# Will this change to a Trainium2 kernel pass its check?

The kernel runs 3 model parts in a row (wan, longf, mobilellm) on the 8 cores of one Trainium2 chip. It is written with Tile and Bass and kept as a source tree under src/, which a build step joins into one file. The check builds it, runs it in the instruction-level simulator with the race detector on, and compares the outputs with a reference. The source before the change passes.

## The change

~~~diff
--- a/src/common/exchange.py
+++ b/src/common/exchange.py
@@ -78,6 +78,17 @@
                 engine.wait_ge(t.line.sent, t.leave)
             engine.clobber_nop([engine.lower_ap(s if _is_ap(s) else s[:]) for s in srcs])
             engine.nop().then_inc(gone, 1)
+    def clear(self, tiles):
+        cleared = self.local("cleared")
+        with self.tc.tile_critical(done={(cleared, 1): tiles}):
+            for t in tiles:
+                last = self.nc.gpsimd.memset(t[:], 0.0)
+            last.then_inc(cleared, 1)
+            self.nc.gpsimd.wait_ge(cleared, 1)
+    def hello(self, arena):
+        dst, src = arena.next("hello"), arena.next("hello")
+        self.nc.gpsimd.memset(src[:], 0.0)
+        return self.swap("hello", dst, src)
     def swap(self, name, dst, src, line=None):
         return self.post(name, lambda r: [Send(r ^ 1, dst[:], src[:])], [dst], [src], line=line)
     def pair_lines(self, n):
--- a/src/longf/qkv.py
+++ b/src/longf/qkv.py
@@ -4,10 +4,8 @@
 from src.longf.config import KT, OWN, SCALE, T, TILE
 RING = (0, 1, 2, 3)
 def halo_buffers(ctx):
-    a, nc = ctx.arena, ctx.nc
-    ctx.l_k_in, ctx.l_v_in = ([a.next(n) for _ in range(2)] for n in ("l_k_in", "l_v_in"))
-    for t in (*ctx.l_k_in, *ctx.l_v_in):
-        nc.gpsimd.memset(t[:], 0.0)
+    ctx.l_k_in, ctx.l_v_in = ([ctx.arena.next(n) for _ in range(2)] for n in ("l_k_in", "l_v_in"))
+    ctx.net.clear([*ctx.l_k_in, *ctx.l_v_in])
 def _halo(ctx, name, own, dst):
     def table(r):
         g, s = divmod(r, 2)
--- a/src/mobilellm/layer.py
+++ b/src/mobilellm/layer.py
@@ -12,8 +12,7 @@
     yield
 def clear_first(ctx):
     ctx.m_kv_in = [ctx.arena.next("m_kv_in") for _ in range(3)]
-    for t in ctx.m_kv_in:
-        ctx.nc.gpsimd.memset(t[:], 0.0)
+    ctx.net.clear(ctx.m_kv_in)
 def clear_shares(ctx):
     ctx.nc.gpsimd.memset(ctx.arena["m_both"][:], 0.0)
 def send_third(ctx, c):
--- a/src/schedule.py
+++ b/src/schedule.py
@@ -20,6 +20,7 @@
 from src.wan import layer as wan
 from src.wan import output as wan_output
 from src.wan import plan as wan_plan
+from src.wan import start as wan_start
 def run(tc, ins, outs, sbuf, psum):
     nc = tc.nc
     stages = wan_plan.STAGES + longf_plan.STAGES + mobilellm_plan.STAGES
@@ -28,6 +29,7 @@
     ctx.net, ctx.tables = Net(tc), Tables(nc)
     holds = [nc.dram_tensor(f"y{i}_hold", shape, BF16) for i, shape in enumerate(([1024, 1536], [640, 768]))]
     with tc.manual_schedule():
+        wan_start.tokens(ctx)
         ctx.rank = nc.partition_id()
         ctx.stream = Stream(tc, arena, wan_plan.loads(ins, ctx.rank) + longf_plan.loads(ins) + mobilellm_plan.loads(ins), "w_up.4")
         ctx.consts = consts.Consts(ctx)
--- a/src/wan/layer.py
+++ b/src/wan/layer.py
@@ -2,31 +2,24 @@
 from src.wan import attention, cross, ffn, ln1, mod, proj, reduce, source, start
 from src.wan.config import HEADS, T
 from src.wan.proj import TURN
-def begin(ctx, clear_first, fetch_more):
-    a = ctx.arena
+def begin(ctx):
     start.inputs(ctx)
     mod.activate(ctx)
-    clear_first(ctx)
-    ctx.stream.ahead(3)
+    ctx.stream.ahead(2)
+    ctx.net.hello(ctx.arena)
     start.vectors(ctx)
-    ctx.stream.ahead(4)
-    start.source_vectors(ctx)
-    start.memory_rows(ctx)
-    ctx.stream.ahead(3)
-    start.more_vectors(ctx)
-    fetch_more()
     ctx.consts.cast()
     mod.condition(ctx)
-    res = [a.next("x0h") for _ in range(2)]
     for t in range(2):
         ln1.stats(ctx, t)
-    ln1.normalize(ctx, 0)
-    drain(mod.own_part(ctx, ["w_mod_a"]))
-    ln1.normalize(ctx, 1)
+    norm, own = [ln1.normalize(ctx, t) for t in range(2)], mod.own_part(ctx, ["w_mod_a"])
+    play((norm[0], 1), (norm[1], 1), (own, None))
+    ctx.stream.hold(ctx.net, ctx.mod_sent[2])
+    ctx.stream.ahead(3)
+    play((norm[0], None), (norm[1], None))
     start.products(ctx)
     drain(mod.land(ctx, 0, ctx.nc.tensor))
     ln1.modulate(ctx)
-    return res
 def after_keys(ctx, res):
     start.rotary(ctx)
     yield
@@ -35,7 +28,7 @@
         yield
     start.source_products(ctx)
     yield
-def keys(ctx):
+def keys(ctx, fetch_more):
     a, nc, vec = ctx.arena, ctx.nc, ctx.vecs["early"]
     sq, sums = a.next("sq"), []
     def done(j, xg):
@@ -45,6 +38,13 @@
     yield from proj.heads(ctx, "w_k", lambda k: a["hT"][:, :, k, :], lambda i: vec.col("g_kn", i), lambda i: a["bg"][:, 6 + i:7 + i],
                           lambda i: vec.col("b_k", i), sq, done)
     t = proj.post_key_sums(ctx, "kstat", sq, "kstat", "kstat_in")
+    ctx.stream.hold(ctx.net, t)
+    ctx.stream.ahead(2)
+    start.memory_rows(ctx)
+    start.source_vectors(ctx)
+    ctx.stream.ahead(3)
+    start.more_vectors(ctx)
+    fetch_more()
     yield
     rk = a.next("rk")
     proj.key_scale(ctx, "kstat", t, "kstat", "kstat_in", rk)
@@ -53,10 +53,11 @@
         nc.vector.tensor_mul(a["k_own"][:, 2 * j:2 * j + 2, :], sums[j][:], wide)
     ctx.k_sent = ctx.net.gather("k", *ctx.k_in, a["k_own"])
     yield
-def values(ctx):
+def values(ctx, clear_first):
     a = ctx.arena
     yield from proj.values(ctx, "w_v", lambda t, k: a["hT"][:, t, k, :], a["v_own"])
     ctx.v_sent = ctx.net.gather("v", *ctx.v_in, a["v_own"])
+    clear_first(ctx)
     yield
 def queries(ctx):
     a, nc, vec = ctx.arena, ctx.nc, ctx.vecs["early"]
@@ -82,8 +83,9 @@
 def run(ctx, clear_first, fetch_more, prepare, half_done):
     a, net, nc = ctx.arena, ctx.net, ctx.nc
     ctx.k_in, ctx.v_in, ctx.sums = [a.next("k_in") for _ in range(3)], [a.next("v_in") for _ in range(3)], {}
-    res = begin(ctx, clear_first, fetch_more)
-    k, v, small = keys(ctx), values(ctx), after_keys(ctx, res)
+    res = [a.next("x0h") for _ in range(2)]
+    begin(ctx)
+    k, v, small = keys(ctx, fetch_more), values(ctx, clear_first), after_keys(ctx, res)
     play((k, 1), (small, 1), (k, HEADS + 1), (small, 1), (v, 2), (k, None), (v, None), (small, 1), (queries(ctx), None), (small, None))
     ctx.stream.hold(net, ctx.arrivals[-1])
     drain(mod.own_part(ctx, ["w_mod_b.0", "w_mod_b.1"]), source_positions(ctx))
--- a/src/wan/ln1.py
+++ b/src/wan/ln1.py
@@ -5,15 +5,17 @@
 from src.wan.mod import mod
 RING = (4, 5, 6, 7)
 def stats(ctx, t):
-    row_stats(ctx, ctx.arena["mv"][:, t, :], ctx.arena["bn"][:, t], ctx.arena["x_rows"][:, t, :], EPS)
+    row_stats(ctx, ctx.arena["mv"][:, t, :], ctx.arena["bn"][:, t], ctx.arena[f"x_rows{t}"][:], EPS)
 def normalize(ctx, t):
     nc, a = ctx.nc, ctx.arena
-    x, n, mv, nT = a["x_rows"], a["n_rows"], a["mv"], a["nT"]
-    nc.vector.tensor_scalar(n[:, t, :], x[:, t, :], mv[:, t, 0:1], mv[:, t, 1:2], op0=ALU.subtract, op1=ALU.mult)
-    rows_to_cols(ctx, RING, n[:, t], KT, lambda k0, m, ps: nc.vector.tensor_copy(nT[:, t, k0:k0 + m, :], ps[:, :, :]), 6)
+    x, n, mv, nT = a[f"x_rows{t}"], a["n_rows"], a["mv"], a["nT"]
+    nc.vector.tensor_scalar(n[:, t, :], x[:], mv[:, t, 0:1], mv[:, t, 1:2], op0=ALU.subtract, op1=ALU.mult)
+    yield
+    rows_to_cols(ctx, RING, n[:, t], KT, lambda k0, m, ps: (nc.scalar.copy if k0 else nc.vector.tensor_copy)(nT[:, t, k0:k0 + m, :], ps[:, :, :]), 6)
+    yield
 def residual(ctx, t, half_res):
     nc = ctx.nc
-    rows_to_cols(ctx, RING, ctx.arena["x_rows"][:, t], KT, lambda k0, m, ps: nc.scalar.mul(half_res[:, k0:k0 + m, :], ps[:, :, :], 0.5), 6)
+    rows_to_cols(ctx, RING, ctx.arena[f"x_rows{t}"], KT, lambda k0, m, ps: nc.scalar.mul(half_res[:, k0:k0 + m, :], ps[:, :, :], 0.5), 6)
 def modulate(ctx):
     nc, a = ctx.nc, ctx.arena
     nT, h, plus = a["nT"], a["hT"], a["mod_plus"]
--- a/src/wan/plan.py
+++ b/src/wan/plan.py
@@ -16,7 +16,7 @@
         Buf("mod_own", (128, 6), F32, s, "w_att", copies=2), Buf("mod_rows", (6, 128), F32, s, "w_att", copies=2),
         Buf("mods_rows", (48, 128), F32, s, "w_att", copies=2), Buf("mods", (128, 72), F32, s, "w_down"),
         Buf("mod_plus", (128, 2, KT), F32, s, "w_up"), Buf("mod_bias", (128, 3, KT), F32, s, "w_down"),
-        Buf("x_rows", (128, 2, 1536), BF16, s, "w_q"), Buf("n_rows", (128, 2, 1536), BF16, s, "w_mod"),
+        *(Buf(f"x_rows{t}", (128, 1536), BF16, s, "w_q") for t in range(2)), Buf("hello", (1, 8), F32, s, "m_out", copies=2), Buf("n_rows", (128, 2, 1536), BF16, s, "w_mod"),
         Buf("bn", (128, 2, 3, 6), F32, s, s), Buf("mv", (128, 2, 2), F32, s, s),
         Buf("nT", (128, 2, KT, 128), BF16, s, "w_mod"),
         Buf("mem_rows", (128, 2, 1536), BF16, s, "w_mem"), Buf("memT", (128, KT, MEM), BF16, "w_q", "w_mem"),
--- a/src/wan/start.py
+++ b/src/wan/start.py
@@ -3,11 +3,13 @@
 from src.common.vectors import Vectors
 from src.wan.config import KT
 RING = (4, 5, 6, 7)
+def tokens(ctx):
+    for t in range(2):
+        x = ctx.arena[f"x_rows{t}"]
+        fetch(ctx, ctx.nc.sync, f"x{t}", [(x[:], ctx.ins["wan_x"][128 * t:128 * t + 128, :])], [x])
 def inputs(ctx):
     nc, a, ins = ctx.nc, ctx.arena, ctx.ins
     fetch(ctx, nc.scalar, "cond", [(a["cond_rows"][:], ins["wan_cond"].rearrange("o (t p) -> (o t) p", p=128))], [a["cond_rows"]])
-    x = a["x_rows"]
-    fetch(ctx, nc.scalar, "x", [(x[:, t, :], ins["wan_x"][128 * t:128 * t + 128, :]) for t in range(2)], [x])
     ctx.vecs["b_mod"] = Vectors(ctx, "b_", [("b_mod", ins["wan_b_mod"])], nc.scalar)
 def vectors(ctx):
     ctx.vecs["early"] = Vectors(ctx, "e_", [(n, ctx.ins["wan_" + n]) for n in ("b_q", "b_k", "g_qn", "g_kn")], ctx.nc.scalar)
~~~

## Review

The diff adds Net.clear and Net.hello to src/common/exchange.py, with a new tile_critical, a local semaphore and a swap whose result is dropped. This look asks how post and local set up semaphores, waits and the done table on which these two new functions rest.

~~~text
$ cat -n src/common/exchange.py | sed -n '1,80p'
1	from dataclasses import dataclass
2	from concourse.replica_groups import get_cc_xor_peer_info
3	N_ARMS = 128
4	RANKS = 8
5	@dataclass
6	class Send:
7	    to: int
8	    out: object
9	    src: object
10	    engines: int = 16
11	    def count(self, rank):
12	        return min(self.engines, 16 if (self.to ^ rank) < 4 else 8)
13	@dataclass
14	class Line:
15	    recv: object
16	    sent: object
17	    arrived: int = 0
18	    left: int = 0
19	@dataclass
20	class Transfer:
21	    line: Line
22	    arrive: int
23	    leave: int
24	    dsts: list
25	    srcs: list
26	def _mask(full, n):
27	    bits = [b for b in range(16) if full >> b & 1][:n]
28	    return sum(1 << b for b in bits)
29	class Net:
30	    def __init__(self, tc):
31	        self.tc, self.nc, self.open, self.shared = tc, tc.nc, {}, {}
32	        self.lines, self.turn, self.pairs = 0, 0, [[], []]
33	    def _peer(self, arm, rank, to, n):
34	        p = get_cc_xor_peer_info(arm.logical, rank ^ to, node_id_4=arm.node_id_4)
35	        return dict(pid=p.peer_pid, routing_id=p.peer_routing_id, dma_engine_mask=_mask(p.peer_dma_mask, n))
36	    def local(self, name):
37	        if name not in self.shared:
38	            self.shared[name] = self.tc.alloc_semaphore("net_" + name)
39	        return self.shared[name]
40	    def line(self, name):
41	        self.lines += 1
42	        return Line(*(self.tc.alloc_semaphore(f"{name}{self.lines}_{end}", fresh=True) for end in ("recv", "sent")))
43	    def post(self, name, table, dsts, srcs, after=None, line=None):
44	        nc = self.nc
45	        sends = {r: table(r) for r in range(RANKS)}
46	        arrive = {r: sum(s.count(q) for q in sends for s in sends[q] if s.to == r) for r in range(RANKS)}
47	        leave = {r: sum(s.count(r) for s in sends[r]) for r in range(RANKS)}
48	        line = line or self.line(name)
49	        all_in, all_out = max(arrive.values()), max(leave.values())
50	        line.arrived, line.left = line.arrived + all_in, line.left + all_out
51	        t = Transfer(line, line.arrived, line.left, dsts, srcs)
52	        posted = self.local("posted")
53	        with self.tc.tile_critical(done={(posted, 1): srcs + dsts}):
54	            if after is not None:
55	                nc.gpsimd.wait_ge(after.line.recv, after.arrive)
56	            for arm in nc.gpsimd.switch_core_id(n=N_ARMS):
57	                r = arm.logical % RANKS
58	                for s in sends[r]:
59	                    nc.gpsimd.remote_dma(s.out, s.src, remote_sem=line.recv, local_sem=line.sent, **self._peer(arm, r, s.to, s.count(r)))
60	                for sem, short in ((line.recv, all_in - arrive[r]), (line.sent, all_out - leave[r])):
61	                    if short:
62	                        nc.gpsimd.sem_inc(sem, short)
63	            nc.gpsimd.nop().then_inc(posted, 1)
64	        self.open[name] = t
65	        return t
66	    def land(self, t, engine):
67	        here = self.local(f"here_{engine.engine.name}")
68	        with self.tc.tile_critical(done={(here, 1): t.dsts}):
69	            engine.wait_ge(t.line.recv, t.arrive)
70	            engine.clobber_nop([engine.lower_ap(d if _is_ap(d) else d[:]) for d in t.dsts])
71	            engine.nop().then_inc(here, 1)
72	        t.dsts = []
73	    def retire(self, engine, *names):
74	        ts = [self.open.pop(name) for name in names]
75	        srcs, gone = [s for t in ts for s in t.srcs], self.local(f"gone_{engine.engine.name}")
76	        with self.tc.tile_critical(done={(gone, 1): srcs}):
77	            for t in ts:
78	                engine.wait_ge(t.line.sent, t.leave)
79	            engine.clobber_nop([engine.lower_ap(s if _is_ap(s) else s[:]) for s in srcs])
80	            engine.nop().then_inc(gone, 1)
~~~

Lines 43-65 show post leaves the transfer in net.open and counts recv and sent, while local reuses one semaphore per name, so both clear calls share cleared. The diff also edits src/schedule.py; this look asks where the open table is used at the run's start and end.

~~~text
$ cat -n src/schedule.py | sed -n '1,70p'
1	from src.common import consts
2	from src.common.arena import Arena, Banks
3	from src.common.context import Ctx
4	from src.common.exchange import Net
5	from src.common.order import chain
6	from src.common.rank0 import store
7	from src.common.stream import Stream, ring_bufs
8	from src.common.tables import Tables
9	from src.common.types import BF16
10	from src.longf import handover as longf_handover
11	from src.longf import layer as longf
12	from src.longf import output as longf_output
13	from src.longf import plan as longf_plan
14	from src.longf import qkv as longf_qkv
15	from src.longf import start as longf_start
16	from src.mobilellm import handover as mobilellm_handover
17	from src.mobilellm import layer as mobilellm
18	from src.mobilellm import plan as mobilellm_plan
19	from src.mobilellm import start as mobilellm_start
20	from src.wan import layer as wan
21	from src.wan import output as wan_output
22	from src.wan import plan as wan_plan
23	def run(tc, ins, outs, sbuf, psum):
24	    nc = tc.nc
25	    stages = wan_plan.STAGES + longf_plan.STAGES + mobilellm_plan.STAGES
26	    arena = Arena(sbuf, [*ring_bufs(stages, "w_cross"), *consts.bufs(stages), *wan_plan.bufs(), *longf_plan.bufs(stages[0]), *mobilellm_plan.bufs(stages[0])], stages)
27	    ctx = Ctx(nc, tc, ins, outs, arena, Banks(psum))
28	    ctx.net, ctx.tables = Net(tc), Tables(nc)
29	    holds = [nc.dram_tensor(f"y{i}_hold", shape, BF16) for i, shape in enumerate(([1024, 1536], [640, 768]))]
30	    with tc.manual_schedule():
31	        ctx.rank = nc.partition_id()
32	        ctx.stream = Stream(tc, arena, wan_plan.loads(ins, ctx.rank) + longf_plan.loads(ins) + mobilellm_plan.loads(ins), "w_up.4")
33	        ctx.consts = consts.Consts(ctx)
34	        handed = []
35	        rest = wan.run(ctx, lambda c: (longf_qkv.halo_buffers(c), mobilellm.clear_first(c)), lambda: (longf_start.fetches(ctx), mobilellm_start.fetches(ctx)),
36	                chain(longf.prepare(ctx), mobilellm.prepare(ctx)), lambda: handed.append(longf_handover.send(ctx)))
37	        mobilellm.clear_shares(ctx)
38	        longf.run(ctx, handed[0], chain(rest, wan_output.rows(ctx)), lambda: handed.append(mobilellm_handover.send_columns(ctx)))
39	        longf_output.rows(ctx)
40	        rows = mobilellm_handover.send_rows(ctx)
41	        h = mobilellm_handover.columns(ctx, handed[1])
42	        held = wan_output.send(ctx, holds[0]), longf_output.send(ctx, holds[1])
43	        def stores():
44	            ctx.stream.ahead(99)
45	            for i, t in enumerate(held):
46	                ctx.net.land(t, nc.sync)
47	                store(ctx, outs[i][:, :], holds[i][:, :])
48	        mobilellm.run(ctx, h, rows, stores)
49	        mobilellm.store_rows(ctx)
50	    ctx.net.retire(nc.sync, *list(ctx.net.open))
~~~

Line 50 of src/schedule.py retires each transfer left open, so hello is waited on its sent count there; landing of hello was not shown. The diff changes stream holds and ahead counts; this look asks where hold, ahead, mod_sent, x_rows and the definitions of post_key_sums and fetch stand over src.

~~~text
$ grep -rnE '\.hold\(|\.ahead\(|def (hold|ahead|fetch|post_key_sums|gather|own_part|drain|play|alloc)|mod_sent|x_rows|cleared|hello|l_k_in|m_kv_in' src
src/wan/proj.py:34:def post_key_sums(ctx, name, sq, stat, stat_in):
src/wan/layer.py:10:    ctx.stream.ahead(3)
src/wan/layer.py:12:    ctx.stream.ahead(4)
src/wan/layer.py:15:    ctx.stream.ahead(3)
src/wan/layer.py:88:    ctx.stream.hold(net, ctx.arrivals[-1])
src/wan/start.py:9:    x = a["x_rows"]
src/wan/plan.py:19:        Buf("x_rows", (128, 2, 1536), BF16, s, "w_q"), Buf("n_rows", (128, 2, 1536), BF16, s, "w_mod"),
src/wan/mod.py:17:def own_part(ctx, slots):
src/wan/mod.py:33:    ctx.mod_sent = n, dst, ctx.net.post(f"mod{n}", lambda r: [Send(q, dst[n * r:n * r + n, :], rows[0:n], 8) for q in range(RANKS)], [dst], [rows])
src/wan/mod.py:36:    nc, a, (n, rows, t) = ctx.nc, ctx.arena, ctx.mod_sent
src/wan/ln1.py:8:    row_stats(ctx, ctx.arena["mv"][:, t, :], ctx.arena["bn"][:, t], ctx.arena["x_rows"][:, t, :], EPS)
src/wan/ln1.py:11:    x, n, mv, nT = a["x_rows"], a["n_rows"], a["mv"], a["nT"]
src/wan/ln1.py:16:    rows_to_cols(ctx, RING, ctx.arena["x_rows"][:, t], KT, lambda k0, m, ps: nc.scalar.mul(half_res[:, k0:k0 + m, :], ps[:, :, :], 0.5), 6)
src/mobilellm/layer.py:14:    ctx.m_kv_in = [ctx.arena.next("m_kv_in") for _ in range(3)]
src/mobilellm/layer.py:15:    for t in ctx.m_kv_in:
src/mobilellm/layer.py:47:    drain(attention.attend(ctx, [a["m_kv"], *ctx.m_kv_in]))
src/mobilellm/start.py:7:def fetches(ctx):
src/mobilellm/plan.py:18:        Buf("m_kv", (128, KV_WIDTH), BF16, "w_up", "m_att"), Buf("m_kv_in", (128, KV_WIDTH), BF16, start, "m_att", copies=3),
src/mobilellm/qkv.py:45:        return [Send(2 * to + s, ctx.m_kv_in[(to ^ g) - 1][:], kv[:]) for to in (3, 2, 1) if to > g]
src/mobilellm/qkv.py:46:    ctx.m_sent = ctx.net.post("m_kv", table, list(ctx.m_kv_in), [kv])
src/schedule.py:44:            ctx.stream.ahead(99)
src/common/stream.py:27:    def ahead(self, n=1):
src/common/stream.py:34:    def hold(self, net, t):
src/common/stream.py:41:            self.ahead()
src/common/order.py:1:def drain(*stages):
src/common/order.py:8:def play(*steps):
src/common/exchange.py:89:    def gather(self, name, near, far, hop, src):
src/common/fetch.py:1:def fetch(ctx, engine, name, pairs, tiles):
src/longf/start.py:7:def fetches(ctx):
src/longf/plan.py:13:        Buf("l_k_in", (128, 3, T), BF16, start, "l_att", copies=2), Buf("l_v_in", (TILE, 2, 384), BF16, start, "l_att", copies=2),
src/longf/attention.py:9:    q, k, v, mask, k_in, v_in = a["l_q"], a["l_k"], a["l_v"], a["l_mask"], ctx.l_k_in, ctx.l_v_in
src/longf/qkv.py:8:    ctx.l_k_in, ctx.l_v_in = ([a.next(n) for _ in range(2)] for n in ("l_k_in", "l_v_in"))
src/longf/qkv.py:9:    for t in (*ctx.l_k_in, *ctx.l_v_in):
src/longf/qkv.py:33:    ctx.halo_k = _halo(ctx, "l_k", k, ctx.l_k_in)
~~~

Line 32 of src/schedule.py builds the Stream with the loads, and the diff moves stream.ahead and adds two stream.hold calls, on the mod and kstat transfers. This look asks what hold waits on, on which engine, and what state ahead leaves behind.

~~~text
$ cat -n src/common/stream.py | sed -n '1,60p'
1	from src.common.arena import Buf
2	from src.common.types import BF16
3	SLOT = 4608
4	SLOTS, MORE = 10, 3
5	def ring_bufs(stages, more_from):
6	    return [Buf("ring", (128, SLOT), BF16, stages[0], stages[-1], copies=SLOTS), Buf("ring_more", (128, SLOT), BF16, more_from, stages[-1], copies=MORE)]
7	class Load:
8	    def __init__(self, name, *parts):
9	        self.name, self.parts = name, parts
10	    def issue(self, tc, slot, sem):
11	        with tc.tile_critical(done={(sem, 16 * len(self.parts)): [slot]}):
12	            for where, cols, src in self.parts:
13	                dst = view(slot, *where)
14	                tc.nc.sync.dma_start(out=dst if cols is None else dst[:, :, cols], in_=src).then_inc(sem, 16)
15	class Stream:
16	    def __init__(self, tc, arena, loads, grow_at):
17	        self.tc, self.arena, self.loads = tc, arena, list(loads)
18	        self.issued, self.slots = 0, {}
19	        self.sems = [tc.alloc_semaphore(f"ring{i}") for i in range(SLOTS + MORE)]
20	        self.order, turn = [], 0
21	        names = [load.name for load in self.loads]
22	        for n in range(len(names)):
23	            at = n - names.index(grow_at)
24	            joined = at >= 0 and at % (SLOTS + MORE) < MORE
25	            self.order.append(SLOTS + at % (SLOTS + MORE) if joined else turn % SLOTS)
26	            turn += not joined
27	    def ahead(self, n=1):
28	        for _ in range(min(n, len(self.loads) - self.issued)):
29	            load, place = self.loads[self.issued], self.order[self.issued]
30	            slot = self.arena.next("ring" if place < SLOTS else "ring_more")
31	            load.issue(self.tc, slot, self.sems[place])
32	            self.issued += 1
33	            self.slots[load.name] = slot
34	    def hold(self, net, t):
35	        here = net.local("held")
36	        with self.tc.tile_critical(done={(here, 1): []}):
37	            self.tc.nc.sync.wait_ge(t.line.recv, t.arrive)
38	            self.tc.nc.sync.nop().then_inc(here, 1)
39	    def get(self, name, off=0, parts=128, shape=None):
40	        while name not in self.slots:
41	            self.ahead()
42	        return view(self.slots[name], off, parts, shape)
43	def view(slot, off, parts, shape):
44	    n = 1
45	    for d in shape:
46	        n *= d
47	    assert off + n <= SLOT, (off, shape)
48	    flat = slot[0:parts, off:off + n]
49	    return flat if len(shape) == 1 else flat.rearrange("p (a b) -> p a b", a=shape[0])
50	def tall(src, cols):
51	    return src.rearrange("(k p) n -> p k n", p=128)[:, :, cols]
~~~

Lines 34-38 of src/common/stream.py show hold waits on sync for a line's recv and then issues a nop that increments held; the hello name was not in the old src. Both clear calls share cleared, which the diff waits at 1 each time. This look asks where the library defines tile_critical, alloc_semaphore and the semaphore race.

~~~text
$ grep -rnE 'tile_critical|def alloc_semaphore|fresh|semaphore race|SemaphoreRace|semaphore_race|sem_race|done=' lib/concourse
(library or docs, not printed)
~~~

The grep pointed to tile_critical at lib/concourse/tile_rust.pyi:849, alloc_semaphore at 734 and SemaphoreRace in lib/concourse/race_detector.pyi:42. The diff's clear waits cleared at 1 inside its critical on both calls. What do the lines from 849 say of counts and waits inside a critical?

~~~text
$ cat -n lib/concourse/tile_rust.pyi | sed -n '845,922p'
(library or docs, not printed)
~~~

Lines 849-855 gave the signature of tile_critical with done as pairs of semaphore and count to tiles, and did not show whether a wait inside is rebased on the second use. What is written in docs of done=, counts and waits in a critical?

~~~text
$ grep -rnE 'done=|tile_critical|semaphore race|SemaphoreRace|cumulative|increments? (can|that|may)' docs
(library or docs, not printed)
~~~

The grep pointed to docs/trainium-docs/programming-models/02-tile.md lines 118-160, which state that done values count from a section's entry. That leaves open whether a wait written in the section body is rebased too. What do lines 116-172 say about waits in the body, and about sections that share a semaphore?

~~~text
$ cat -n docs/trainium-docs/programming-models/02-tile.md | sed -n '116,172p'
(library or docs, not printed)
~~~

Line 157 answers that Tile keeps counting a semaphore listed in done= until the context closes and raises the body's own wait_ge by what had been counted when the section began, so clear's wait at 1 is rebased at its second use. Open: hello's recv (src/common/exchange.py:42, 59) has no land in the diff. What do lines 173-200 require of an arriving send that nobody awaits?

~~~text
$ cat -n docs/trainium-docs/programming-models/02-tile.md | sed -n '173,200p'
(library or docs, not printed)
~~~

Lines 173-180 showed no rule for an arrival that nobody awaits; item 7 wants increments from other cores ordered with a handshake in the body, because such increments are not held back until the earlier section's count is complete. Line 42 of src/common/exchange.py takes recv with fresh=True, which the earlier grep placed at lib/concourse/tile_rust.pyi:734. What does the library say happens to a fresh semaphore at context close?

~~~text
$ cat -n lib/concourse/tile_rust.pyi | sed -n '730,775p'
(library or docs, not printed)
~~~

Lines 734-747 answer that a semaphore from alloc_semaphore, fresh or not, is cleared and given back at the close of the context, unless a call of free_semaphores in a critical section has already done so. The diff gives hello's recv no waiter through land or hold, and schedule.py line 50 waits on sent. Do the docs say how the race detector treats a clear, or a missing wait, against another core's increments?

~~~text
$ grep -rnE '[Ss]emaphore.*(clear|increment).*(race|order|close|end)|[Rr]ace detector|remote_sem|recv.*(wait|arriv)' docs
(library or docs, not printed)
~~~

Those lines did not show the detector's rule for a clear against another core's increments, so it stays open. In the diff hello goes through swap and begin drops its Transfer. Which transfers in src does some line land, wait on by recv or retire, and which lines issue on sync, where the new holds stand?

~~~text
$ grep -rnE '\.land\(|\.retire\(|\.post\(|\.swap\(|\.gather\(|\.recv|nc\.sync|after=|\.open\b|all_engine_barrier' src
src/wan/proj.py:39:    return ctx.net.swap(name, a[stat_in], a[stat])
src/wan/proj.py:42:    ctx.net.land(t, nc.vector)
src/wan/proj.py:44:    ctx.net.retire(nc.vector, name)
src/wan/proj.py:52:    return ctx.net.swap(name, stat_in, stat)
src/wan/proj.py:55:    ctx.net.land(t, nc.vector)
src/wan/proj.py:57:    ctx.net.retire(nc.vector, name)
src/wan/cross.py:35:    ctx.sums[t] = ctx.net.swap(f"cq{t}", stat_in, stat)
src/wan/output.py:19:    return ctx.net.post("y0", table, [hold[:, :]], [src])
src/wan/layer.py:27:    drain(mod.land(ctx, 0, ctx.nc.tensor))
src/wan/layer.py:54:    ctx.k_sent = ctx.net.gather("k", *ctx.k_in, a["k_own"])
src/wan/layer.py:59:    ctx.v_sent = ctx.net.gather("v", *ctx.v_in, a["v_own"])
src/wan/layer.py:76:    yield from mod.land(ctx, 24, ctx.nc.tensor)
src/wan/layer.py:80:    ctx.net.retire(ctx.nc.vector, "source")
src/wan/layer.py:94:        net.land(t, nc.tensor)
src/wan/layer.py:103:        net.land(t, nc.tensor)
src/wan/layer.py:106:    net.retire(nc.tensor, "k_near", "k_far", "k_hop", "v_near", "v_far", "v_hop")
src/wan/start.py:17:    ctx.vecs["source"] = Vectors(ctx, "s_", [(n, ctx.ins["wan_" + n]) for n in ("b_ck", "g_ckn", "g_cqn")], ctx.nc.sync)
src/wan/start.py:20:    ctx.vecs["wan"] = Vectors(ctx, "w_", [(n, ctx.ins["wan_" + n]) for n in names], ctx.nc.sync)
src/wan/start.py:42:    fetch(ctx, ctx.nc.sync, "mem", [(rows[:], ctx.ins["wan_mem"].rearrange("(t p) d -> p t d", p=128))], [rows])
src/wan/source.py:40:    return ctx.net.post("source", table, [ck, cv, sums], [a["ck_part"], a["cv_part"], a["ck_sum"]])
src/wan/source.py:43:    ctx.net.land(sent, nc.vector)
src/wan/mod.py:33:    ctx.mod_sent = n, dst, ctx.net.post(f"mod{n}", lambda r: [Send(q, dst[n * r:n * r + n, :], rows[0:n], 8) for q in range(RANKS)], [dst], [rows])
src/wan/mod.py:37:    ctx.net.land(t, engine)
src/wan/mod.py:44:    ctx.net.retire(nc.vector, f"mod{n}")
src/mobilellm/handover.py:15:    return ctx.net.post("m_in", table, [dst], [blocks])
src/mobilellm/handover.py:19:    ctx.net.land(sent, nc.scalar)
src/mobilellm/handover.py:44:    return ctx.net.post("m_rows", table, [dst], [src])
src/mobilellm/layer.py:26:    ctx.m_rows_sent.append(ctx.net.post(f"y2{c}", table, [hold], [y]))
src/mobilellm/layer.py:32:    ctx.m_share_sent = ctx.net.post("y2share", table, [both], [share])
src/mobilellm/layer.py:35:    ctx.net.land(ctx.m_share_sent, nc.vector)
src/mobilellm/layer.py:38:        ctx.net.land(t, ctx.nc.sync)
src/mobilellm/layer.py:45:    net.land(ctx.m_sent, nc.tensor)
src/mobilellm/layer.py:46:    net.retire(nc.tensor, "m_in", "m_rows")
src/mobilellm/layer.py:48:    net.retire(nc.tensor, "m_kv")
src/mobilellm/layer.py:49:    net.land(rows_sent, nc.vector)
src/mobilellm/start.py:9:    ctx.vecs["mobilellm"] = Vectors(ctx, "m_", [(n, ins["mobilellm_" + n]) for n in ("g_a", "g_m")], nc.sync)
src/mobilellm/start.py:10:    fetch(ctx, nc.sync, "m_cs", [(a["m_cs"][:, i, :], ins["mobilellm_" + n][:, :]) for i, n in enumerate(("cos", "sin"))], [a["m_cs"]])
src/mobilellm/start.py:17:    fetch(ctx, nc.sync, "m_edge", [(edge[:], src[bass.ds(ctx.rank, 1), :, :].rearrange("o p c -> (o p) c"))], [edge])
src/mobilellm/qkv.py:46:    ctx.m_sent = ctx.net.post("m_kv", table, list(ctx.m_kv_in), [kv])
src/schedule.py:46:                ctx.net.land(t, nc.sync)
(72 lines in all)
~~~

The grep shows lands for many transfers and was cut at 40 of 72 lines, so it is not a complete list; it shows Vectors and fetches on sync, some of which the diff places behind the holds. Cleared's rebased count is closed. Memory placement and the detector's exact rule stay open. Does the check report hello's recv, cleared at close without a wait?

## Verdict

1. The change splits x_rows, moves both clears behind the v gather, adds two stream holds on sync, and posts a hello swap in begin.
2. Clear: both sections share cleared. Tile's page says a body's own wait_ge on a semaphore listed in done= is raised by what had been counted at the section's entry, so the second wait at 1 cannot be met by the first increment. GpSimd passes only after the last memset. The w_mod_b part (layer.py:89) is posted later to all ranks (mod.py:33), before the longf run (schedule.py:38), so early halo writes look unlikely.
3. Holds: stream.py:34-38 waits on sync for recv of mod and kstat. Sync then carries loads, Vectors and fetches; get (stream.py:39-42) issues missing loads in the order of the load list, so a wait cycle is unlikely, though not every reader was traced.
4. Memory: hello adds two small tiles and x_rows keeps its total; placement was not read, so this stays open with low weight.
5. Hello: post (exchange.py:43-65) lets the peer increment a fresh recv. In the lines read, land, hold and post with after= wait on recv, and none of them is given hello; begin drops its Transfer. schedule.py:50 retires it, but retire (73-80) waits on sent, this core's own outgoing half. The docstring of alloc_semaphore has the semaphore cleared at the close of the context, unless free_semaphores, called in a critical section, did it before, so the peer's increment has no wait ordering it before that clear. This weighs most: likely a semaphore race.

Forecast: semaphore race.

## The check

~~~text
tile_stack_wan_longf_mobilellm.py: 49 modules, 1960 lines
E   concourse.bass_interp.WorkerRaceCondition: Worker process crashed during simulation: 2 (exit code 1), 4 (exit code 1), 7 (exit code 1), 8 (exit code 1)
E   Worker 2 raised bass_rust.SemaphoreRace: Pool (I-33682) clears semaphore 119:hello1_recv from 16 to 0 but is not ordered after these increments of it, which may then land after it:
E     core 0 (I-179) (incremented it to 16)
E   (The other workers' errors are in this exception's `raised`, and on stderr.)
1 failed
~~~

## Finding the cause

The answer is yes: Pool clears hello1_recv at 16 without order after the increment of core 0. This look asks how the check's log names other races or crashes, so that the cure covers each of them.

~~~text
$ grep -rnE 'Race|clears semaphore|incremented it|raised |uninitialized|deadlock' check.log
29:bass_rust.SemaphoreRace: Pool (I-33682) clears semaphore 119:hello1_recv from 16 to 0 but is not ordered after these increments of it, which may then land after it:
44:bass_rust.SemaphoreRace: Pool (I-33682) clears semaphore 119:hello1_recv from 16 to 0 but is not ordered after these increments of it, which may then land after it:
59:bass_rust.SemaphoreRace: Pool (I-33682) clears semaphore 119:hello1_recv from 16 to 0 but is not ordered after these increments of it, which may then land after it:
74:bass_rust.SemaphoreRace: Pool (I-33682) clears semaphore 119:hello1_recv from 16 to 0 but is not ordered after these increments of it, which may then land after it:
89:E   concourse.bass_interp.WorkerRaceCondition: Worker process crashed during simulation: 2 (exit code 1), 4 (exit code 1), 7 (exit code 1), 8 (exit code 1)
90:E   Worker 2 raised bass_rust.SemaphoreRace: Pool (I-33682) clears semaphore 119:hello1_recv from 16 to 0 but is not ordered after these increments of it, which may then land after it:
91:E     core 0 (I-179) (incremented it to 16)
~~~

The post in src/common/exchange.py stores each transfer in net.open, and hello is a name the change added to the source. This look asks which lines in src now name hello, and whether some line lands it or reads its tile.

~~~text
$ grep -rnE hello src
src/wan/layer.py:9:    ctx.net.hello(ctx.arena)
src/wan/plan.py:19:        *(Buf(f"x_rows{t}", (128, 1536), BF16, s, "w_q") for t in range(2)), Buf("hello", (1, 8), F32, s, "m_out", copies=2), Buf("n_rows", (128, 2, 1536), BF16, s, "w_mod"),
src/common/exchange.py:88:    def hello(self, arena):
src/common/exchange.py:89:        dst, src = arena.next("hello"), arena.next("hello")
src/common/exchange.py:91:        return self.swap("hello", dst, src)
~~~

The tile hello lives from the first stage to m_out by the plan in the diff, and a land would name its dst once more. This look asks how src/common/arena.py, imported at src/schedule.py line 2, places a tile, and what happens to it after its last stage.

~~~text
$ cat -n src/common/arena.py | sed -n '1,70p'
1	from dataclasses import dataclass
2	from concourse import mybir
3	BANK = 2048
4	LIMIT = 212_800
5	@dataclass(frozen=True)
6	class Buf:
7	    name: str
8	    shape: tuple
9	    dtype: object
10	    first: str
11	    last: str
12	    copies: int = 1
13	    @property
14	    def slot_bytes(self):
15	        n = 1
16	        for d in self.shape[1:]:
17	            n *= d
18	        return -(-n * mybir.dt.size(self.dtype) // 32) * 32
19	    @property
20	    def bytes(self):
21	        return self.slot_bytes * self.copies
22	def place(bufs, stages):
23	    at = {s: i for i, s in enumerate(stages)}
24	    span = {b.name: (at[b.first], at[b.last]) for b in bufs}
25	    long = lambda b: 1 + span[b.name][1] - span[b.name][0]
26	    for key in (lambda b: -b.bytes * long(b), lambda b: -b.bytes * long(b) ** 2, lambda b: -b.bytes * long(b) ** 0.5,
27	                lambda b: (-long(b), -b.bytes), lambda b: -b.bytes, lambda b: (span[b.name][0], -b.bytes)):
28	        placed, lost = _lowest(sorted(bufs, key=key), span)
29	        if not lost:
30	            return placed
31	    raise AssertionError(f"SBUF plan: no room for {lost}")
32	def _lowest(bufs, span):
33	    placed = {}
34	    for b in bufs:
35	        lo, hi = span[b.name]
36	        assert lo <= hi, b.name
37	        taken = sorted((placed[o.name], placed[o.name] + o.bytes) for o in bufs
38	                       if o.name in placed and span[o.name][0] <= hi and lo <= span[o.name][1])
39	        off = 0
40	        for a, z in taken:
41	            if off + b.bytes <= a:
42	                break
43	            off = max(off, z)
44	        if off + b.bytes > LIMIT:
45	            return placed, b.name
46	        placed[b.name] = off
47	    return placed, None
48	class Arena:
49	    def __init__(self, pool, bufs, stages):
50	        self.pool, self.bufs = pool, {b.name: b for b in bufs}
51	        assert len(self.bufs) == len(bufs), "two buffers of one name"
52	        self.offsets, self.made, self.turn = place(bufs, stages), {}, {}
53	    def __getitem__(self, name):
54	        if name not in self.made:
55	            self.made[name] = self.next(name)
56	        return self.made[name]
57	    def next(self, name):
58	        b = self.bufs[name]
59	        turn = self.turn[name] = self.turn.get(name, -1) + 1
60	        off = self.offsets[name] + b.slot_bytes * (turn % b.copies)
61	        return self.pool.tile(list(b.shape), b.dtype, name=f"{name}_{turn}", offset=off)
62	class Banks:
63	    def __init__(self, pool):
64	        self.pool, self.turn, self.count = pool, {}, 0
65	    def take(self, ring, shape, dtype):
66	        turn = self.turn[ring] = self.turn.get(ring, -1) + 1
67	        self.count += 1
68	        bank = ring[turn % len(ring)]
69	        return self.pool.tile(list(shape), dtype, name=f"ps{self.count}", offset=bank * BANK)
~~~

Those lines show pool.tile at fixed offsets per life span. Lines 88, 89 and 91 of src/common/exchange.py and line 9 of src/wan/layer.py are the only lines that name hello beyond its plan entry, and none lands it. This look asks whether m_out is the last stage.

~~~text
$ grep -rnE 'STAGES *=|m_out' src
src/wan/cross.py:55:            nc.scalar.activation(p[u][:, 256 * j:256 * j + 256], ps[u][:, j, :], ACT.Exp, bias=st[u][:, 2 + j:3 + j], scale=rc[:], accum_out=st[u][:, 4 + j:5 + j])
src/wan/plan.py:6:STAGES = ["w_start", "w_mod", "w_kv", "w_q", "w_mem", "w_att", "w_cross", "w_ln2", "w_up", "w_down", "w_out"]
src/wan/plan.py:19:        *(Buf(f"x_rows{t}", (128, 1536), BF16, s, "w_q") for t in range(2)), Buf("hello", (1, 8), F32, s, "m_out", copies=2), Buf("n_rows", (128, 2, 1536), BF16, s, "w_mod"),
src/wan/plan.py:55:        Buf("y_rows", (128, 2, 1536), BF16, "w_out", "m_out"),
src/mobilellm/plan.py:5:STAGES = ["m_in", "m_qkv", "m_att", "m_o", "m_norm", "m_ff", "m_down", "m_out"]
src/mobilellm/plan.py:20:        Buf("m_st", (128, 4), F32, start, "m_out", copies=6),
src/mobilellm/plan.py:24:        Buf("m_x1", (128, D), F32, "m_o", "m_out"), Buf("m_n", (128, D), BF16, "m_o", "m_norm"),
src/mobilellm/plan.py:25:        Buf("m_ss", (128, 5), F32, start, "m_out"),
src/mobilellm/plan.py:27:        Buf("m_y", (128, D), BF16, "m_down", "m_out"), Buf("m_hold", (128, 4, 384), BF16, "m_qkv", "m_out", copies=2), Buf("m_both", (128, 2, 4, 384), BF16, "w_out", "m_out"),
src/mobilellm/plan.py:28:        Buf("m_share", (128, 384), BF16, "m_down", "m_out"),
src/mobilellm/sublayer.py:26:        nc.scalar.activation(a["m_n"][:, WIDTH * c:WIDTH * c + WIDTH], out, ACT.Square, accum_out=ss[:, c:c + 1])
src/common/softmax.py:13:    nc.scalar.activation(p, ps, ACT.Exp, bias=nbias, scale=scale, accum_out=total)
src/longf/plan.py:5:STAGES = ["l_in", "l_qkv", "l_att", "l_o", "l_up", "l_down", "l_out"]
src/longf/plan.py:23:        Buf("l_y", (128, KT, T), BF16, "l_down", "l_out"), Buf("l_rows", (TILE, 2, 768), BF16, "l_out", "m_out"),
~~~

A land for hello fits best beside the closing retire of src/schedule.py, where sync already waits for each open transfer's sent count. This look asks how those lines read now that the change is in, so that the edit matches them.

~~~text
$ cat -n src/schedule.py | sed -n '28,52p'
28	    ctx = Ctx(nc, tc, ins, outs, arena, Banks(psum))
29	    ctx.net, ctx.tables = Net(tc), Tables(nc)
30	    holds = [nc.dram_tensor(f"y{i}_hold", shape, BF16) for i, shape in enumerate(([1024, 1536], [640, 768]))]
31	    with tc.manual_schedule():
32	        wan_start.tokens(ctx)
33	        ctx.rank = nc.partition_id()
34	        ctx.stream = Stream(tc, arena, wan_plan.loads(ins, ctx.rank) + longf_plan.loads(ins) + mobilellm_plan.loads(ins), "w_up.4")
35	        ctx.consts = consts.Consts(ctx)
36	        handed = []
37	        rest = wan.run(ctx, lambda c: (longf_qkv.halo_buffers(c), mobilellm.clear_first(c)), lambda: (longf_start.fetches(ctx), mobilellm_start.fetches(ctx)),
38	                chain(longf.prepare(ctx), mobilellm.prepare(ctx)), lambda: handed.append(longf_handover.send(ctx)))
39	        mobilellm.clear_shares(ctx)
40	        longf.run(ctx, handed[0], chain(rest, wan_output.rows(ctx)), lambda: handed.append(mobilellm_handover.send_columns(ctx)))
41	        longf_output.rows(ctx)
42	        rows = mobilellm_handover.send_rows(ctx)
43	        h = mobilellm_handover.columns(ctx, handed[1])
44	        held = wan_output.send(ctx, holds[0]), longf_output.send(ctx, holds[1])
45	        def stores():
46	            ctx.stream.ahead(99)
47	            for i, t in enumerate(held):
48	                ctx.net.land(t, nc.sync)
49	                store(ctx, outs[i][:, :], holds[i][:, :])
50	        mobilellm.run(ctx, h, rows, stores)
51	        mobilellm.store_rows(ctx)
52	    ctx.net.retire(nc.sync, *list(ctx.net.open))
~~~

src/mobilellm/plan.py line 5 ends its stages with m_out, and line 25 of src/schedule.py before the change puts that list last, so no later stage reuses hello. This run asks whether a land of hello on sync, before the closing retire, orders the clear behind the peer's increment.

The message names hello1_recv, cleared by Pool from 16 to 0 without order after another core's increment. Net.hello (src/common/exchange.py:88-91) posts through swap, so each core's remote_dma at line 59 of the source before the change adds 16 to its peer's recv. src/wan/layer.py:9, added by the change, drops the returned Transfer, and the grep for hello shows no land or hold. The retire at src/schedule.py:52 waits on sent, which shows that this core's own send has left, and says nothing of the peer's send arriving. recv comes from alloc_semaphore, whose semaphores Tile clears at the close of the context, unless free_semaphores, called in a critical section, did it before. With no wait on recv, that clear has no order after the peer's increment, which may land after it.

~~~diff
--- a/src/schedule.py
+++ b/src/schedule.py
@@ -49,5 +49,6 @@
                 store(ctx, outs[i][:, :], holds[i][:, :])
         mobilellm.run(ctx, h, rows, stores)
         mobilellm.store_rows(ctx)
+        ctx.net.land(ctx.net.open["hello"], nc.sync)
     ctx.net.retire(nc.sync, *list(ctx.net.open))
 
~~~

The check will likely pass: sync waits for hello1_recv to reach 16 on each core, which orders the clear behind the peer's increment. The hello exchange stays early, and the wait stands at the end of sync's work, so likely little time is lost. A second hidden fault, masked by this one, is the remaining risk.

~~~text
tile_stack_wan_longf_mobilellm.py: 49 modules, 1961 lines
Relative error of output 0 in the simulator: 4.532e-03
Relative error of output 1 in the simulator: 6.809e-03
Relative error of output 2 in the simulator: 7.194e-03
1 passed
~~~

## Why

Net.hello in src/common/exchange.py posts a swap in which each core's remote_dma increments its peer's hello1_recv. In the change, begin in src/wan/layer.py drops the returned Transfer, and no line naming hello lands or holds it. The closing retire in src/schedule.py waits on sent, the count of the core's own outgoing send, not on recv. The first run raised SemaphoreRace: Pool cleared hello1_recv from 16 to 0 without order after core 0's increment. The patch added one line, a land of hello on sync before that retire, and that run passed; the runs do not separate land's wait on recv from its clobber_nop.

In these runs, the hello exchange failed with a wait on its sent count and none on its recv before the clear, and held once sync also waited for the recv count.

Read before the verdict: src/common/exchange.py:1-80, src/schedule.py:1-70, src/common/stream.py:1-60, lib/concourse/tile_rust.pyi:845-922, docs/trainium-docs/programming-models/02-tile.md:116-172, docs/trainium-docs/programming-models/02-tile.md:173-200, lib/concourse/tile_rust.pyi:730-775.
